# Will this change to a Trainium2 kernel pass its check?

The kernel runs 3 model parts in a row (whispe, codegen350, persimmon) on the 8 cores of one Trainium2 chip. It is written with Tile and Bass and kept as a source tree under src/, which a build step joins into one file. The check builds it, runs it in the instruction-level simulator with the race detector on, and compares the outputs with a reference. The source before the change passes.

## The change

~~~diff
--- a/src/codegen350/order.py
+++ b/src/codegen350/order.py
@@ -23,6 +23,8 @@
     before_out.send(K, 1)
     ffn.up(K, 1, 0)
     ffn.gelu(K, 1, 0)
+    for k in (2, 3):
+        fuse.chunk(K, k)
     K.pe.wait_ge(K.sem.rr, 4)
     K.pe.wait_ge(K.sem.ve, 2)
     scores.score_half(K, HEADS, 3, 1, 0)
--- a/src/common/scores.py
+++ b/src/common/scores.py
@@ -26,7 +26,7 @@
     q0, out = 256 * b + 128 * T, m.bank(A.score_banks[h], 2)
     K.pe.wait_ge(*(gate or (S.mx, u - 1)))
     for k0, k1 in ((0, 512), (512, A.keys)):
-        ins = K.pe.matmul(out[:, k0:k1], lhsT=m.qn[heads(h), q0 : q0 + 128], rhs=m.kn[heads(h), k0:k1], start=True, stop=True)
+        ins = K.pe.matmul(out[:, k0:k1], lhsT=m.qa[:, h, q0 : q0 + 128], rhs=m.ka[:, h, k0:k1], start=True, stop=True)
     ins.then_inc(S.sc, 1)
     K.dve.wait_ge(S.sc, u - 3)
     i = 2 * h + T
--- a/src/persimmon/loads.py
+++ b/src/persimmon/loads.py
@@ -1,7 +1,7 @@
 from src.common.kit import row
 from src.common.stream import gated
 from src.persimmon.config import DOWN
-BEHIND = {1: "r_h1", 5: "r_h2", 9: "r_h4", 29: "r_h5"}
+BEHIND = {0: "r_h1", 4: "r_h4", 29: "r_h5"}
 def loads(K):
     S, m, w = K.sem, K.mem, lambda n: K.ins["persimmon_" + n]
     wu = w("w_up").rearrange("(f j p u) n -> p (f j) u n", f=2, j=4, u=2)
--- a/src/whispe/order.py
+++ b/src/whispe/order.py
@@ -37,11 +37,13 @@
     K.pe.wait_ge(K.sem.hevv, 4)
     first_scores.part(K, 1)
     K.pe.wait_ge(K.sem.qe, 9)
+    K.pe.wait_ge(K.sem.aug, 12)
     scores.score_unit(K, HEADS, 1, 1, 0, 0, (K.sem.hev, 20))
     scores.score_unit(K, HEADS, 1, 1, 0, 1, (K.sem.mp, 3))
+    consts.warm(K, 4, 6)
     scores.maxima_row(K, HEADS, 0, 0)
     vectors.later_vectors(K)
-    K.pe.wait_ge(K.sem.aug, 12)
+    consts.warm(K, 7, 6)
 def stats(K, b):
     for i in (2 * b, 2 * b + 1):
         norm_in.stats(K, i)
@@ -108,8 +110,6 @@
         ffn.up(K, 1, m)
         if m == 0:
             quadnorm.turn(K, 2, 2)
-        if m % 2:
-            fuse.chunk(K, m // 2)
     tables.widen(K)
     ffn.down_first(K, 1)
     out.add(K, 0)
@@ -126,7 +126,7 @@
         if m == 1:
             quadnorm.turn(K, 3, 0)
         if m % 2:
-            fuse.chunk(K, 2 + m // 2)
+            fuse.chunk(K, m // 2)
     ffn.down_first(K, 2)
     out.add(K, 1)
     next_norm.read(K, 1)
~~~

## Review

The diff alters four files: it moves one PE wait, adds consts.warm calls, swaps qn/kn for qa/ka in score_unit, changes BEHIND and moves fuse.chunk. Starting from the whispe/order.py hunks, what order does each engine follow around score_unit, warm and fuse.chunk there?

~~~text
$ cat -n src/whispe/order.py | sed -n '1,80p'
1	from src.codegen350 import norm as next_norm
2	from src.codegen350 import tables
3	from src.common import consts, exchange, quadnorm, scores, softmax, vectors
4	from src.persimmon import fuse
5	from src.whispe import ffn, first_scores, norm_in, oproj, out, qkv
6	from src.whispe.config import HEADS
7	def heads(K):
8	    K.act.preload_act_table_set("exp_and_others")
9	    keep_columns = vectors.first_columns(K)
10	    consts.warm(K, 44, 6)
11	    stats(K, 0)
12	    for i in (0, 1):
13	        norm_in.normalize(K, i)
14	        norm_in.turn(K, i)
15	    keep_columns()
16	    consts.warm(K, 12, 6)
17	    stats(K, 1)
18	    norm_in.gain(K, 0)
19	    for i in (2, 3):
20	        norm_in.normalize(K, i)
21	        norm_in.turn(K, i)
22	    stats(K, 2)
23	    qkv.project(K, 0)
24	    norm_in.gain(K, 1)
25	    keep(K, 0)
26	    for i in (4, 5):
27	        norm_in.normalize(K, i)
28	        norm_in.turn(K, i)
29	    qkv.project(K, 1)
30	    norm_in.gain(K, 2)
31	    keep(K, 1)
32	    qkv.project_qk(K, 2)
33	    first_scores.part(K, 0)
34	    qkv.project_v(K, 2)
35	    keep(K, 2)
36	    exchange.hello(K)
37	    K.pe.wait_ge(K.sem.hevv, 4)
38	    first_scores.part(K, 1)
39	    K.pe.wait_ge(K.sem.qe, 9)
40	    scores.score_unit(K, HEADS, 1, 1, 0, 0, (K.sem.hev, 20))
41	    scores.score_unit(K, HEADS, 1, 1, 0, 1, (K.sem.mp, 3))
42	    scores.maxima_row(K, HEADS, 0, 0)
43	    vectors.later_vectors(K)
44	    K.pe.wait_ge(K.sem.aug, 12)
45	def stats(K, b):
46	    for i in (2 * b, 2 * b + 1):
47	        norm_in.stats(K, i)
48	def keep(K, b):
49	    for x in range(3):
50	        qkv.keep(K, b, x)
51	def rounds(K):
52	    unit = lambda r, T, h: scores.score_unit(K, HEADS, r, r, T, h)
53	    between = {
54	        0: lambda: unit(1, 1, 0),
55	        1: lambda: unit(1, 1, 1),
56	        2: lambda: unit(2, 0, 0),
57	        3: lambda: (K.pe.wait_ge(K.sem.colv, 2), scores.maxima_row(K, HEADS, 1, 1, bank=7)),
58	        5: lambda: unit(2, 0, 1),
59	        6: lambda: unit(2, 1, 0),
60	        7: lambda: unit(2, 1, 1),
61	        9: lambda: oproj.turn(K, 0),
62	        10: lambda: (scores.maxima_row(K, HEADS, 2, 2), vectors.quad_tables(K)),
63	        11: lambda: oproj.project(K, 0),
64	        15: lambda: (quadnorm.combine(K, 0), oproj.finish(K, 0)),
65	    }
66	    piece = lambda n: softmax.piece(K, HEADS, n // 6, n // 6, n % 6)
67	    values = lambda n: softmax.values(K, HEADS, n // 6, n // 6, n % 6)
68	    piece(0)
69	    piece(1)
70	    for n in range(18):
71	        first = n and n % 6 == 0
72	        if not first:
73	            values(n)
74	        if n % 6 == 5:
75	            if n == 5:
76	                exchange.wait_hello(K)
77	            oproj.deal_mix(K, n // 6)
78	        ahead = n not in (10, 11)
79	        if ahead and n < 16:
80	            piece(n + 2)
~~~

With the diff, those lines place the moved aug wait ahead of score_unit at line 40, after first_scores.part and the hevv and qe waits. Following the diff's names aug, qa, ka, qn, kn, warm and r_h1: where is each allocated, written, incremented and waited on across src/?

~~~text
$ grep -rnE '(\baug\b|\bqa\b|\bka\b|\bqn\b|\bkn\b|def warm|score_unit)' src
src/common/arena.py:42:    ("qn", [128, 768], BF), ("kn", [128, 768], BF), ("qa", [128, 2, 768], BF), ("ka", [128, 2, 768], BF), ("v", [128, 6, 2, 65], BF),
src/common/consts.py:23:    for t, eng in ((m.ka, nc.gpsimd), (m.qa, nc.vector)):
src/common/consts.py:25:    nc.gpsimd.memset(m.ka[64:65, :, :], 1.0)
src/common/consts.py:38:def warm(K, n, bank):
src/common/scores.py:12:            ins = K.pe.matmul(out[h][:, k0:k1], lhsT=m.qn[heads(h), q0 : q0 + 128], rhs=m.kn[heads(h), k0:k1], start=True, stop=not A.causal or k1 < top)
src/common/scores.py:24:def score_unit(K, A, r, b, T, h, gate=None):
src/common/scores.py:29:        ins = K.pe.matmul(out[:, k0:k1], lhsT=m.qn[heads(h), q0 : q0 + 128], rhs=m.kn[heads(h), k0:k1], start=True, stop=True)
src/common/scores.py:44:    K.act.copy(out=m.qa[64:65, :, block(b)], in_=out.rearrange("o (h q) -> o h q", h=2)).then_inc(S.mq, 1)
src/common/sems.py:4:    q qe aug
src/common/softmax.py:13:        ins = K.pe.matmul(bank[:, at : 256 * h + 256], lhsT=m.ka[:, h, 128 * k : 128 * k + 128], rhs=m.qa[:, h, 256 * b + f : 256 * b + 256], start=True, stop=not diagonal)
src/whispe/order.py:40:    scores.score_unit(K, HEADS, 1, 1, 0, 0, (K.sem.hev, 20))
src/whispe/order.py:41:    scores.score_unit(K, HEADS, 1, 1, 0, 1, (K.sem.mp, 3))
src/whispe/order.py:44:    K.pe.wait_ge(K.sem.aug, 12)
src/whispe/order.py:52:    unit = lambda r, T, h: scores.score_unit(K, HEADS, r, r, T, h)
src/whispe/first_scores.py:14:                m.bank(BANKS[T][h])[:, 0 : k1 - k0], lhsT=m.qn[heads(h), 128 * T : 128 * T + 128], rhs=m.kn[heads(h), k0:k1], start=True, stop=True
src/whispe/qkv.py:40:    dst, apart = ((m.qn, m.qa), (m.kn, m.ka))[x]
src/whispe/qkv.py:51:        K.pool.tensor_copy(out=apart[0:64, h, block(b)], in_=dst[heads(h), block(b)]).then_inc(S.aug, 1)
src/persimmon/norm.py:7:    K.pool.wait_ge(K.sem.aug, 20)
src/codegen350/tables.py:6:    K.pool.wait_ge(S.aug, AUG0)
src/codegen350/qkv.py:40:        K.pool.wait_ge(S.aug, AUG0 + 4)
src/codegen350/qkv.py:51:        K.dve.tensor_tensor(out=(m.qn, m.kn)[x][:, block(b)], in0=m.turn_1[:, x, :], in1=m.turn_2[:, x, :], op=ALU.add).then_inc(S.rr, 1)
src/codegen350/qkv.py:53:    for x, (src, dst) in enumerate(((m.qn, m.qa), (m.kn, m.ka))):
src/codegen350/qkv.py:56:            K.pool.tensor_copy(out=dst[0:64, h, block(b)], in_=src[heads(h), block(b)]).then_inc(S.aug, 1)
src/codegen350/qkv.py:69:    K.pe.wait_ge(K.sem.aug, AUG0 + 8)
~~~

The grep shows score_unit is called only from whispe/order.py, qa and ka filled by K.pool.tensor_copy at whispe/qkv.py:51 with an aug increment, and row 64 of qa written at scores.py:44. From the scores.py hunk: which waits, banks and counters do score_unit and maxima_row use, and what row count does the matmul contract?

~~~text
$ cat -n src/common/scores.py | sed -n '1,50p'
1	from src.common.kit import ALU, AX, BF, block, heads
2	def score_half(K, A, r, b, T, banks=None, after=None):
3	    S, m, banks = K.sem, K.mem, banks or A.score_banks
4	    q0 = 256 * b + 128 * T
5	    top = q0 + 128 if A.causal else A.keys
6	    out = [m.bank(banks[h], 2 if A.keys > 512 else 1) for h in range(2)]
7	    K.pe.wait_ge(S.mx, 4 * r + 2 * T if after is None else after)
8	    spans = [(k, min(top, k + 512)) for k in range(0, top, 512)]
9	    for k0, k1 in spans:
10	        for h in range(2):
11	            last = not A.causal and k1 == top
12	            ins = K.pe.matmul(out[h][:, k0:k1], lhsT=m.qn[heads(h), q0 : q0 + 128], rhs=m.kn[heads(h), k0:k1], start=True, stop=not A.causal or k1 < top)
13	            if last:
14	                ins.then_inc(S.sc, 1)
15	    if A.causal:
16	        for h in range(2):
17	            K.pe.matmul(out[h][:, q0:top], lhsT=m.ident[:], rhs=m.mask_qk[:], start=False, stop=True).then_inc(S.sc, 1)
18	    K.dve.wait_ge(S.sc, 4 * r + 2 * T - 2)
19	    width = 1024 if A.keys > 512 else 512
20	    step = (banks[1] - banks[0]) * 512 // width
21	    first = banks[0] * 512 // width
22	    both = m.psum[:].rearrange("q (x k) -> q x k", k=width)[:, first : first + step + 1 : step, 0:top]
23	    K.dve.tensor_reduce(out=m.mcol[:, r % 2, T::2], in_=both, axis=AX.X, op=ALU.max, negate=True).then_inc(S.mx, 2)
24	def score_unit(K, A, r, b, T, h, gate=None):
25	    S, m, u = K.sem, K.mem, 4 * r + 2 * T + h
26	    q0, out = 256 * b + 128 * T, m.bank(A.score_banks[h], 2)
27	    K.pe.wait_ge(*(gate or (S.mx, u - 1)))
28	    for k0, k1 in ((0, 512), (512, A.keys)):
29	        ins = K.pe.matmul(out[:, k0:k1], lhsT=m.qn[heads(h), q0 : q0 + 128], rhs=m.kn[heads(h), k0:k1], start=True, stop=True)
30	    ins.then_inc(S.sc, 1)
31	    K.dve.wait_ge(S.sc, u - 3)
32	    i = 2 * h + T
33	    K.dve.tensor_reduce(out=m.mcol[:, r % 2, i : i + 1], in_=out[:, 0 : A.keys], axis=AX.X, op=ALU.max, negate=True).then_inc(S.mx, 1)
34	def maxima_row(K, A, r, b, bank=None):
35	    S, m, n = K.sem, K.mem, A.piece0[r]
36	    out = m.bank(4 + n % 2 if bank is None else bank).bitcast(BF)[64:65, 0:512]
37	    K.pe.wait_ge(S.mx, 4 * r + 4)
38	    if n >= 2 and bank is None:
39	        K.pe.wait_ge(S.ex, n - 1)
40	    for i in range(4):
41	        ins = K.pe.transpose(out[:, 128 * i : 128 * i + 128], m.mcol[:, r % 2, i : i + 1], m.ident[:])
42	    ins.then_inc(S.mr, 1)
43	    K.act.wait_ge(S.mr, r + 1)
44	    K.act.copy(out=m.qa[64:65, :, block(b)], in_=out.rearrange("o (h q) -> o h q", h=2)).then_inc(S.mq, 1)
~~~

The grep pointed to consts.py:23-25 for the fill of ka and qa and to consts.py:38 for warm. What values and rows are filled there, with which semaphores, and which operands and PSUM region does warm(K, n, bank) use?

~~~text
$ cat -n src/common/consts.py | sed -n '1,45p'
1	from src.common.kit import ALU, AX, BF, F32, row, rows_of
2	def units(K):
3	    nc, m = K.nc, K.mem
4	    nc.gpsimd.memset(m.ident[:], 1.0)
5	    nc.gpsimd.affine_select(out=m.ident[:], in_=m.ident[:], pattern=[[-1, 128]], compare_op=ALU.is_equal, fill=0.0, base=0, channel_multiplier=1)
6	    nc.vector.memset(m.ones[:], 1.0)
7	    nc.vector.memset(m.half[:], -0.5)
8	    nc.vector.memset(m.sel[:], 0.0)
9	    nc.vector.tensor_reduce(out=m.s16[:], in_=m.ident[:].rearrange("k (r p) -> k p r", r=8), axis=AX.X, op=ALU.add)
10	    for T in range(2):
11	        nc.vector.tensor_copy(out=m.sel[:, T, 16 * T : 16 * T + 16], in_=m.s16[:])
12	    nc.vector.tensor_reduce(out=m.s32[:], in_=m.ident[:].rearrange("k (j t) -> k t j", j=4), axis=AX.X, op=ALU.add)
13	    for j in range(4):
14	        nc.vector.tensor_scalar(out=m.quad[:, j, :], in0=m.s32[:], scalar1=0.25, scalar2=None, op0=ALU.mult)
15	def masks(K):
16	    nc, m = K.nc, K.mem
17	    for mask, sign in ((m.mask_qk, 1), (m.mask_kq, -1)):
18	        nc.gpsimd.memset(mask[:], 0.0)
19	        nc.gpsimd.affine_select(out=mask[:], in_=mask[:], pattern=[[-sign, 128]], compare_op=ALU.is_ge, fill=-(2.0**100), base=0, channel_multiplier=sign)
20	    pairs, unit = (t[:].rearrange("k (i e) -> k i e", e=2) for t in (m.swap, m.ident))
21	    nc.vector.tensor_scalar(out=pairs[:, :, 0], in0=unit[:, :, 1], scalar1=-1.0, scalar2=None, op0=ALU.mult)
22	    nc.vector.tensor_copy(out=pairs[:, :, 1], in_=unit[:, :, 0])
23	    for t, eng in ((m.ka, nc.gpsimd), (m.qa, nc.vector)):
24	        eng.memset(t[64:128].rearrange("p h t -> p (h t)").bitcast(F32), 0.0)
25	    nc.gpsimd.memset(m.ka[64:65, :, :], 1.0)
26	    nc.gpsimd.memset(m.v[:, :, :, 64:65], 1.0)
27	    for a in range(4):
28	        rows = rows_of(a)
29	        unit = m.ident[rows, 32 * a : 32 * a + 4][0:4].unsqueeze(2).broadcast_to([4, 4, 32])
30	        nc.gpsimd.tensor_copy(out=m.spread[rows][0:4].rearrange("p (j t) -> p j t", j=4), in_=unit)
31	def first_vectors(K):
32	    nc, m, w = K.nc, K.mem, lambda n: K.ins["whispe_" + n]
33	    for at, n in ((0, "g_a"), (4, "b_a")):
34	        nc.scalar.dma_start(out=m.veca[at : at + 4, :], in_=w(n).rearrange("(j c) -> j c", j=4))
35	    nc.scalar.dma_start(out=m.veca[8:9, 0:128], in_=row(w("b_q")))
36	    nc.scalar.dma_start(out=m.veca[8:9, 128:256], in_=row(w("b_k")))
37	    nc.scalar.dma_start(out=m.bv1[:], in_=row(w("b_v")))
38	def warm(K, n, bank):
39	    for _ in range(n):
40	        K.pe.matmul(K.mem.bank(bank)[:, 0:128], lhsT=K.mem.ident[:], rhs=K.mem.ident[:], start=True, stop=True)
~~~

consts.py:38-40 shows warm writes columns 0:128 of the given bank, and consts.py:24-25 zeroes rows 64:128 of qa and ka with row 64 of ka set to 1.0; scores.py:35-44 uses bank 4 plus parity for the maxima unless a bank is passed. Following bank from scores.py:26: which whispe and shared code places live PSUM data in bank 6?

~~~text
$ grep -rnE '(\bbank\(|BANKS|score_banks|\bbank=)' src
src/common/arena.py:65:    def bank(self, i, n=1):
src/common/consts.py:40:        K.pe.matmul(K.mem.bank(bank)[:, 0:128], lhsT=K.mem.ident[:], rhs=K.mem.ident[:], start=True, stop=True)
src/common/vectors.py:17:    out = K.mem.bank(7).bitcast(BF)
src/common/vectors.py:33:        K.pe.matmul(m.bank(a)[:, 0:256], lhsT=m.spread[rows_of(a)][0:4], rhs=m.vecq[rows_of(a)][0:4], start=True, stop=True).then_inc(S.tp4, 1)
src/common/vectors.py:36:        K.act.copy(out=m.tableq[:, a : a + 2, :], in_=m.bank(a, 2).rearrange("p (a c) -> p a c", a=2)[:, :, 0:256]).then_inc(S.tq4, 1)
src/common/fold.py:4:    S, m, out = K.sem, K.mem, K.mem.bank(6)[:, 0:256]
src/common/fold.py:19:    K.dve.tensor_tensor(out=m.y[:, f, :], in0=m.bank(6)[:, 0:256], in1=residual, op=ALU.add).then_inc(S.yq, 1)
src/common/quadnorm.py:5:    return K.mem.bank(7 if q in (0, 2) else 6)
src/common/ffn.py:4:    return K.mem.bank(t % 4 // 2)[:, 256 * (t % 2) : 256 * (t % 2) + 256]
src/common/ffn.py:22:            K.mem.bank(2 + d % 4), lhsT=l[:, 128 * T : 128 * T + 128], rhs=r[:, 512 * n : 512 * n + 512],
src/common/ffn.py:33:    (K.act.copy if T == 0 else K.dve.tensor_copy)(out=dst, in_=K.mem.bank(2 + d % 4)).then_inc((S.ea, S.ev)[T], 1)
src/common/scores.py:3:    S, m, banks = K.sem, K.mem, banks or A.score_banks
src/common/scores.py:6:    out = [m.bank(banks[h], 2 if A.keys > 512 else 1) for h in range(2)]
src/common/scores.py:26:    q0, out = 256 * b + 128 * T, m.bank(A.score_banks[h], 2)
src/common/scores.py:34:def maxima_row(K, A, r, b, bank=None):
src/common/scores.py:36:    out = m.bank(4 + n % 2 if bank is None else bank).bitcast(BF)[64:65, 0:512]
src/common/softmax.py:5:    bank = m.bank(4 + n % 2)
src/common/softmax.py:24:    bank = m.bank(A.mix_bank)
src/common/softmax.py:41:    rows = m.bank(A.mix_bank)[:, 0:260].rearrange("q (g c) -> q g c", g=4)
src/common/heads.py:7:    score_banks: tuple
src/whispe/config.py:4:HEADS = Attention(keys=768, causal=False, piece0={0: 0, 1: 6, 2: 12}, score_banks=(0, 2), mix_bank=6)
src/whispe/norm_in.py:23:    return K.mem.bank(2 * (b % 2), 2).bitcast(BF).rearrange("p (c t) -> p c t", c=8)
src/whispe/order.py:57:        3: lambda: (K.pe.wait_ge(K.sem.colv, 2), scores.maxima_row(K, HEADS, 1, 1, bank=7)),
src/whispe/first_scores.py:2:BANKS = ((2, 3), (5, 7))
src/whispe/first_scores.py:14:                m.bank(BANKS[T][h])[:, 0 : k1 - k0], lhsT=m.qn[heads(h), 128 * T : 128 * T + 128], rhs=m.kn[heads(h), k0:k1], start=True, stop=True
src/whispe/first_scores.py:19:        a, b = BANKS[T]
src/whispe/qkv.py:6:    return K.mem.bank(4 + b % 2)
src/whispe/qkv.py:8:    return K.mem.bank(6 + b % 2)[:, 0:256]
src/persimmon/fuse.py:35:                    m.bank(n)[32 * g : 32 * g + 32], lhsT=m.bcol[:, c, :], rhs=m.wu3[:, c, 512 * n : 512 * n + 512], start=s == 0, stop=s == 3
src/persimmon/fuse.py:40:        K.act.copy(out=m.brow[:, 512 * n : 512 * n + 512], in_=m.bank(n)).then_inc(S.be, 1)
src/persimmon/fuse.py:42:    S, m, out = K.sem, K.mem, K.mem.bank(7)[:, 0:8]
src/persimmon/out.py:8:    S, m, out = K.sem, K.mem, K.mem.bank(6 + n % 2)[:, 0:128]
src/codegen350/config.py:6:HEADS = Attention(keys=512, causal=True, piece0={3: 18, 4: 22}, score_banks=(2, 3), mix_bank=7)
src/codegen350/tables.py:17:    out = m.bank(7).bitcast(BF)
src/codegen350/order.py:50:    scores.maxima_row(K, HEADS, 4, 0, bank=0)
src/codegen350/ffn.py:21:    out = m.bank(HEADS.mix_bank).bitcast(BF)[:, 640:896]
src/codegen350/qkv.py:15:    outs = (m.bank(2)[:, 0:256], m.bank(2)[:, 256:512], m.bank(3)[:, 0:256])
src/codegen350/qkv.py:30:        K.act.copy(out=m.turn_q[:, x, :], in_=m.bank(2)[:, 256 * x : 256 * x + 256]).then_inc(S.rq, 1)
src/codegen350/qkv.py:32:    K.act.copy(out=m.turn_v[:], in_=m.bank(3)[:, 0:256]).then_inc(S.vt, 1)
src/codegen350/qkv.py:44:        K.pe.matmul(m.bank(4 + x)[:, 0:256], lhsT=m.swap[:], rhs=m.turn_q[:, x, :], start=True, stop=True).then_inc(S.sw, 1)
(42 lines in all)
~~~

The earlier grep pointed to whispe/first_scores.py:14, which writes BANKS[T][h] from qn and kn ahead of the added warm. Which banks does it fill, who drains them, and which of sc, mp and mx does that drain count towards the gate (mp, 3) at order.py:41?

~~~text
$ cat -n src/whispe/first_scores.py | sed -n '1,40p'
1	from src.common.kit import ALU, AX, heads
2	BANKS = ((2, 3), (5, 7))
3	def part(K, part):
4	    S, m = K.sem, K.mem
5	    k0, k1 = ((0, 512), (512, 768))[part]
6	    K.pe.wait_ge(S.qe, (6, 8)[part])
7	    if part == 0:
8	        K.pe.wait_ge(S.hev, 16)
9	    for T in range(2):
10	        if part:
11	            K.pe.wait_ge(S.mp, T + 1)
12	        for h in range(2):
13	            ins = K.pe.matmul(
14	                m.bank(BANKS[T][h])[:, 0 : k1 - k0], lhsT=m.qn[heads(h), 128 * T : 128 * T + 128], rhs=m.kn[heads(h), k0:k1], start=True, stop=True
15	            )
16	        ins.then_inc(S.sc0, 1)
17	    for T in range(2):
18	        K.dve.wait_ge(S.sc0, 2 * part + T + 1)
19	        a, b = BANKS[T]
20	        both = m.psum[:].rearrange("q (x k) -> q x k", k=512)[:, a : b + 1 : b - a, 0 : k1 - k0]
21	        out = m.mcol[:, 0, T::2] if part else m.mpart[:, T]
22	        K.dve.tensor_reduce(out=out, in_=both, axis=AX.X, op=ALU.max, negate=True).then_inc(S.mp, 1)
23	    if part:
24	        K.dve.wait_ge(S.mp, 4)
25	        cols = m.mcol[:, 0, :].rearrange("q (h T) -> q T h", h=2)
26	        K.dve.tensor_tensor(out=cols, in0=cols, in1=m.mpart[:], op=ALU.min).then_inc(S.mx, 4)
~~~

first_scores.py fills banks 2, 3, 5 and 7 and drains them with DVE counts in mp, then mx; config.py:4 gives score_banks 0 and 2 of two banks each, and whispe/qkv.py:8 puts a tile in bank 6 for even b, where both warms write. Who drains that tile, and who feeds hevv, hev, qe and aug?

~~~text
$ cat -n src/whispe/qkv.py | sed -n '1,60p'
1	from src.common.kit import ACT, block, halves_first, heads
2	from src.common.stream import landed
3	from src.whispe.config import load
4	from src.whispe.norm_in import wait_chunk
5	def bank_qk(K, b):
6	    return K.mem.bank(4 + b % 2)
7	def bank_v(K, b):
8	    return K.mem.bank(6 + b % 2)[:, 0:256]
9	def project(K, b):
10	    project_qk(K, b)
11	    project_v(K, b)
12	def project_qk(K, b):
13	    S, m, o = K.sem, K.mem, bank_qk(K, b)
14	    if b == 2:
15	        K.pe.wait_ge(S.qe, 3)
16	    for x, (w, name) in enumerate(((m.wq1, "wq"), (m.wk1, "wk"))):
17	        K.pe.wait_ge(*landed(K, load(name)))
18	        for c in range(8):
19	            if x == 0:
20	                wait_chunk(K, b, c)
21	            ins = K.pe.matmul(o[:, 256 * x : 256 * x + 256], lhsT=w[:, c, :], rhs=m.h1[:, c, block(b)], start=c == 0, stop=c == 7)
22	        ins.then_inc(S.q, 1)
23	def project_v(K, b):
24	    S, m = K.sem, K.mem
25	    K.pe.wait_ge(*landed(K, load("wv")))
26	    if b == 1:
27	        K.pe.wait_ge(S.colv, 1)
28	    for T in range(2):
29	        out, at = bank_v(K, b)[:, 128 * T : 128 * T + 128], 256 * b + 128 * T
30	        K.pe.matmul(out, lhsT=m.ones[0:1, 0:128], rhs=m.bv1[:], start=True, stop=False)
31	        for c in range(8):
32	            ins = K.pe.matmul(out, lhsT=m.h1[:, c, at : at + 128], rhs=m.wv1[:, c, :], start=False, stop=c == 7)
33	    ins.then_inc(S.q, 1)
34	def keep(K, b, x):
35	    S, m = K.sem, K.mem
36	    K.act.wait_ge(S.q, 3 * b + max(x + 1, 2))
37	    if x == 2:
38	        K.act.copy(out=m.v[:, 2 * b : 2 * b + 2, :, 0:64], in_=bank_v(K, b).rearrange("p (T h c) -> p T h c", T=2, h=2)).then_inc(S.qe, 1)
39	        return
40	    dst, apart = ((m.qn, m.qa), (m.kn, m.ka))[x]
41	    bias = m.cola[:, 2 + x, 8:9]
42	    out = dst[:, block(b)]
43	    src = bank_qk(K, b)[:, 256 * x : 256 * x + 256]
44	    if x == 0:
45	        out, src = halves_first(out), src.rearrange("q (s T p) -> q s T p", s=8, T=2)
46	    K.act.activation(out=out, in_=src, func=ACT.Identity, bias=bias).then_inc(S.qe, 1)
47	    if b == 0:
48	        K.pool.wait_ge(S.pw1, 6)
49	    K.pool.wait_ge(S.qe, 3 * b + x + 1)
50	    for h in range(2):
51	        K.pool.tensor_copy(out=apart[0:64, h, block(b)], in_=dst[heads(h), block(b)]).then_inc(S.aug, 1)
~~~

whispe/qkv.py:38 empties bank 6 for b=2 on ACT with the ninth qe, and order.py:39 waits for it ahead of both warms; lines 49-51 give aug on Pool from those qe. From the persimmon/loads.py hunk: what does BEHIND key and which gate does each load lose or move to?

~~~text
$ cat -n src/persimmon/loads.py | sed -n '1,60p'
1	from src.common.kit import row
2	from src.common.stream import gated
3	from src.persimmon.config import DOWN
4	BEHIND = {1: "r_h1", 5: "r_h2", 9: "r_h4", 29: "r_h5"}
5	def loads(K):
6	    S, m, w = K.sem, K.mem, lambda n: K.ins["persimmon_" + n]
7	    wu = w("w_up").rearrange("(f j p u) n -> p (f j) u n", f=2, j=4, u=2)
8	    wd = w("w_down").rearrange("(k p) n -> p k n", p=128)
9	    out = [
10	        *[(m.wu3[:, c], wu[:, c // 2, c % 2]) for low in range(8) for c in (low, low + 8)],
11	        *[
12	            (m.wd3[:, k, cols], wd[:, k, cols], (S.fu, 8) if k < 2 else (S.q, 9) if k < 6 else (S.zp, 3))
13	            for k in DOWN for cols in (slice(0, 1024), slice(1024, 2048))
14	        ],
15	        (m.bd3[:], row(w("b_down")), (S.dn, 12)),
16	    ]
17	    return gated(K, out, BEHIND)
~~~

persimmon/fuse.py is unread but for the lines of the bank grep, which showed it at banks n (lines 35 and 40) and at bank 7 (line 42). From the moved fuse.chunk hunks: which waits, banks and loaded tiles does each chunk use, and who counts them?

~~~text
$ cat -n src/persimmon/fuse.py | sed -n '1,60p'
1	from src.common.kit import ACT, ALU
2	from src.common.stream import landed
3	from src.persimmon.config import load
4	GAIN, BIAS, UP = 8, 16, 4
5	def chunk(K, c):
6	    S, m = K.sem, K.mem
7	    j, u = divmod(c, 2)
8	    K.act.wait_ge(*landed(K, load(f"wu{8 + c}")))
9	    if c >= 2:
10	        K.act.wait_ge(S.fu, c - 1)
11	    tmp = m.tmp3[:, c % 2, :]
12	    K.act.activation(out=tmp, in_=m.wu3[:, 8 + c, :], func=ACT.Copy, scale=m.colb[:, u, GAIN + 4 + j : GAIN + 5 + j]).then_inc(S.fa, 1)
13	    K.dve.wait_ge(*landed(K, load(f"wu{c}")))
14	    if c == 0:
15	        K.dve.wait_ge(S.zp, 3)
16	    K.dve.wait_ge(S.fa, c + 1)
17	    g0 = m.colb[:, u, GAIN + j : GAIN + j + 1]
18	    K.dve.scalar_tensor_tensor(out=m.w3[:, c, :], in0=m.wu3[:, c, :], scalar=g0, in1=tmp, op0=ALU.mult, op1=ALU.add).then_inc(S.fu, 1)
19	def columns(K):
20	    m = K.mem
21	    src = m.colb[:, 0:2, BIAS : BIAS + 8].rearrange("p u r -> p r u").unsqueeze(3).broadcast_to([128, 8, 2, 32])
22	    K.dve.tensor_copy(out=m.bcol[:].rearrange("p (r u) x -> p r u x", u=2), in_=src).then_inc(K.sem.bc, 1)
23	def bias_rows(K):
24	    S, m = K.sem, K.mem
25	    K.pe.wait_ge(S.bc, 1)
26	    K.pe.wait_ge(S.mq, 5)
27	    K.pe.wait_ge(S.ge, 20)
28	    for n in range(2):
29	        for s in range(4):
30	            for g in range(4):
31	                c = 4 * s + g
32	                if n == 0:
33	                    K.pe.wait_ge(*landed(K, load(f"wu{c}")))
34	                ins = K.pe.matmul(
35	                    m.bank(n)[32 * g : 32 * g + 32], lhsT=m.bcol[:, c, :], rhs=m.wu3[:, c, 512 * n : 512 * n + 512], start=s == 0, stop=s == 3
36	                )
37	        ins.then_inc(S.br, 1)
38	    for n in range(2):
39	        K.act.wait_ge(S.br, n + 1)
40	        K.act.copy(out=m.brow[:, 512 * n : 512 * n + 512], in_=m.bank(n)).then_inc(S.be, 1)
41	def bias_sum(K):
42	    S, m, out = K.sem, K.mem, K.mem.bank(7)[:, 0:8]
43	    K.pe.wait_ge(S.be, 2)
44	    for t in range(8):
45	        ins = K.pe.matmul(out[:, t : t + 1], lhsT=m.brow[:, 128 * t : 128 * t + 128], rhs=m.ones[:, 0:1], start=True, stop=True)
46	    ins.then_inc(S.bs, 1)
47	    K.dve.wait_ge(S.bs, 1)
48	    up = m.colb[:, 2:4, UP : UP + 4].rearrange("p v r -> p r v")
49	    K.dve.scalar_tensor_tensor(
50	        out=m.bup3[:].rearrange("p (r v) -> p r v", v=2), in0=out.rearrange("p (r v) -> p r v", v=2), scalar=1.0 / 32, in1=up, op0=ALU.mult, op1=ALU.add
51	    ).then_inc(S.bu, 1)
~~~

arena.py:42 places qa and ka, and arena.py:65 defines bank. From arena.py: which tiles lie where, so that a load moved by the BEHIND change may fall on a live tile?

~~~text
$ cat -n src/common/arena.py | sed -n '1,80p'
1	from math import prod
2	from concourse import mybir
3	from src.common.kit import BF, F32
4	BASE, TOP = 16512, 229344
5	def lay(at, *rows):
6	    plan = {}
7	    for name, shape, dtype in rows:
8	        plan[name] = (shape, dtype, at)
9	        at += (prod(shape[1:]) * (4 if dtype == F32 else 2) + 31) // 32 * 32
10	    return plan, at
11	A, END_A = lay(
12	    BASE,
13	    ("x", [128, 6, 1024], BF), ("h1", [128, 8, 768], BF),
14	    ("wq1", [128, 8, 128], BF), ("wk1", [128, 8, 128], BF), ("wv1", [128, 8, 128], BF),
15	    ("bv1", [1, 128], BF), ("bo1", [1, 1024], BF),
16	)
17	A2, _ = lay(BASE, ("tmp3", [128, 2, 1024], BF), ("wide", [128, 2, 4, 128], BF))
18	A3, END_A3 = lay(BASE, ("wd3", [128, 8, 2048], BF))
19	B, END_B = lay(END_A, ("wo1", [128, 8, 1024], BF), ("wu1", [128, 8, 512], BF), ("wd1", [128, 4, 1024], BF))
20	B2, END_B2 = lay(
21	    END_A,
22	    ("w3", [128, 8, 1024], BF),
23	    ("turn_q", [128, 2, 256], BF), ("turn_1", [128, 2, 256], F32), ("turn_2", [128, 2, 256], F32), ("turn_v", [128, 256], BF),
24	    ("relu3", [128, 4, 256], F32), ("bd3", [1, 2048], BF), ("brow", [128, 1024], BF),
25	)
26	C, END_C = lay(
27	    END_B,
28	    ("wq2", [128, 8, 128], BF), ("wk2", [128, 8, 128], BF), ("wv2", [128, 8, 128], BF),
29	    ("wo2", [128, 1024], BF), ("wu2", [128, 8, 512], BF), ("wd2", [128, 4, 1024], BF),
30	)
31	D, END_D = lay(END_C, ("wu3", [128, 16, 1024], BF))
32	E, END_E = lay(
33	    END_D,
34	    ("ident", [128, 128], BF), ("ones", [128, 128], BF), ("sel", [128, 2, 32], BF),
35	    ("quad", [128, 4, 32], F32), ("mask_qk", [128, 128], BF), ("mask_kq", [128, 128], BF),
36	    ("swap", [128, 128], BF), ("s16", [128, 16], F32), ("s32", [128, 32], F32), ("half", [128, 1], F32),
37	    ("veca", [9, 256], BF), ("vecb", [24, 256], BF), ("cola", [128, 4, 9], F32), ("colb", [128, 4, 24], F32),
38	    ("bd12", [33, 1024], BF),
39	    ("vecq", [128, 256], BF), ("spread", [128, 128], BF), ("tableq", [128, 4, 256], BF),
40	    ("cos", [128, 512], BF), ("sin", [128, 512], BF), ("rcos", [128, 4, 16], BF), ("rsin", [128, 4, 16], BF),
41	    ("stat1", [128, 6, 2, 6], F32), ("mv1", [128, 6, 2], F32), ("rstd1", [128, 6], F32),
42	    ("qn", [128, 768], BF), ("kn", [128, 768], BF), ("qa", [128, 2, 768], BF), ("ka", [128, 2, 768], BF), ("v", [128, 6, 2, 65], BF),
43	    ("mcol", [128, 2, 4], BF), ("mpart", [128, 2, 2], BF), ("pT", [128, 4, 2, 256], BF), ("rsum", [128, 4], F32),
44	    ("mix", [128, 5, 2, 128], BF), ("mixT", [128, 2, 256], BF), ("mixg", [32, 3, 8, 128], BF), ("mixgT", [128, 2, 8, 32], BF), ("xq", [128, 3, 256], BF), ("z", [128, 3, 256], F32),
45	    ("stat", [128, 6, 6], F32), ("mv", [128, 6, 2], F32), ("var", [128, 6], F32), ("rstd", [128, 6], F32),
46	    ("cent", [128, 2, 256], F32), ("hq", [128, 2, 256], BF), ("hT", [128, 6, 256], BF),
47	    ("every", [128, 3, 8, 256], BF), ("hid", [128, 2, 4, 256], BF), ("part", [128, 2, 2, 1024], BF), ("pe", [128, 3, 2, 1024], BF),
48	    ("y", [128, 5, 256], BF), ("y3", [128, 4, 128], BF),
49	)
50	E1, _ = lay(E["mixg"][2], ("bcol", [128, 16, 32], BF), ("bup3", [128, 8], F32))
51	PRELUDE = ("s16", "s32")
52	assert A3["wd3"][2] + 6 * 4096 <= A["wq1"][2]
53	assert END_A3 <= END_A and END_B2 <= END_B and END_E <= TOP, (END_A3 - END_A, END_B2 - END_B, END_E - TOP)
54	class Arena:
55	    def __init__(self, nc, stack):
56	        stack.enter_context(nc.sbuf_tensor("arena", [128, TOP - BASE], mybir.dt.uint8))
57	        self.psum = stack.enter_context(nc.psum_tensor("banks", [128, 8 * 512], F32))
58	        self.placed = []
59	        for plan in (A, A2, A3, B, B2, C, D, E, E1):
60	            for name, (shape, dtype, at) in plan.items():
61	                t = nc.alloc_sbuf_tensor_at(name, shape, dtype, offset=at)
62	                setattr(self, name, t)
63	                if name not in PRELUDE:
64	                    self.placed.append(t)
65	    def bank(self, i, n=1):
66	        return self.psum[:, 512 * i : 512 * (i + n)]
~~~

loads.py:10 orders wu0, wu8, wu1, wu9, so the changed BEHIND puts indices 4 to 7, the tiles of chunks 2 and 3, behind r_h4, where BEHIND had r_h1 at 1, r_h2 at 5 and r_h4 at 9; arena.py lays w3 on wo1, and fuse.py:14-15 waits zp 3. From the codegen350/order.py hunk: what precedes the moved chunks, and where do chunks 4 onward and the fourth exchange stand?

~~~text
$ cat -n src/codegen350/order.py | sed -n '1,80p'
1	from src.codegen350 import ffn, out, qkv
2	from src.codegen350.config import HEADS
3	from src.common import exchange, quadnorm, scores, softmax
4	from src.persimmon import fuse
5	from src.persimmon import norm as next_norm
6	from src.whispe import order as before
7	from src.whispe import out as before_out
8	def layer(K):
9	    qkv.project(K, 0, range(1))
10	    quadnorm.turn(K, 4, 1)
11	    qkv.project(K, 0, range(1, 3))
12	    qkv.take(K, 0)
13	    qkv.rotate(K, 0)
14	    qkv.turn_values(K, 0)
15	    ffn.up(K, 0, 0)
16	    ffn.gelu(K, 0, 0)
17	    K.pool.wait_ge(*quadnorm.arrived(K, 4))
18	    before.deal(K, 2)
19	    K.pe.wait_ge(K.sem.rq, 2)
20	    K.pe.wait_ge(K.sem.ve, 1)
21	    heads(K, 1)
22	    before_out.send(K, 0)
23	    before_out.send(K, 1)
24	    ffn.up(K, 1, 0)
25	    ffn.gelu(K, 1, 0)
26	    K.pe.wait_ge(K.sem.rr, 4)
27	    K.pe.wait_ge(K.sem.ve, 2)
28	    scores.score_half(K, HEADS, 3, 1, 0)
29	    ffn.up(K, 1, 1)
30	    ffn.gelu(K, 1, 1)
31	    K.act.preload_act_table_set("exp_and_others")
32	    scores.score_half(K, HEADS, 3, 1, 1)
33	    ffn.up(K, 0, 1, tiles=(0,))
34	    scores.maxima_row(K, HEADS, 3, 1)
35	    ffn.up(K, 0, 1, tiles=(1,))
36	    qkv.wait_heads(K)
37	    softmax.piece(K, HEADS, 3, 1, 0)
38	    softmax.piece(K, HEADS, 3, 1, 1)
39	    K.pe.wait_ge(K.sem.ge, 18)
40	    K.pe.wait_ge(K.sem.hs, 5)
41	    scores.score_half(K, HEADS, 4, 0, 0, banks=(0, 6))
42	    softmax.piece(K, HEADS, 3, 1, 2)
43	    softmax.values(K, HEADS, 3, 1, 0)
44	    softmax.piece(K, HEADS, 3, 1, 3)
45	    softmax.values(K, HEADS, 3, 1, 1)
46	    scores.score_half(K, HEADS, 4, 0, 1, banks=(0, 6))
47	    softmax.values(K, HEADS, 3, 1, 2)
48	    softmax.values(K, HEADS, 3, 1, 3)
49	    ffn.mixed(K, 1)
50	    scores.maxima_row(K, HEADS, 4, 0, bank=0)
51	    ffn.down_first(K, 1, range(1))
52	    ffn.turn_mix(K, 1)
53	    ffn.down_first(K, 1, range(1, 2))
54	    softmax.piece(K, HEADS, 4, 0, 0)
55	    softmax.piece(K, HEADS, 4, 0, 1)
56	    pieces(K, 1)
57	    before_out.add(K, 2)
58	    for k in (4, 5):
59	        fuse.chunk(K, k)
60	    K.pool.wait_ge(K.sem.r_p[3][1], exchange.HERE)
61	    before_out.send(K, 2)
62	    softmax.values(K, HEADS, 4, 0, 0)
63	    softmax.values(K, HEADS, 4, 0, 1)
64	    ffn.mixed(K, 0)
65	    ffn.gelu(K, 0, 1)
66	    ffn.down_first(K, 0, range(1))
67	    out.add(K, 1)
68	    next_norm.read(K)
69	    ffn.down_first(K, 0, range(1, 2))
70	    ffn.turn_mix(K, 0)
71	    quadnorm.combine(K, 5)
72	    next_norm.finish(K)
73	    for T in range(2):
74	        ffn.down(K, 0, 0, T)
75	    quadnorm.turn(K, 5, 2)
76	    for T in range(2):
77	        ffn.down(K, 0, 1, T)
78	    for k in (6, 7):
79	        fuse.chunk(K, k)
80	    K.pool.wait_ge(*quadnorm.arrived(K, 5))
~~~

codegen350/order.py puts the moved chunks after quadnorm.arrived(K, 4) on Pool at line 17 and before chunks 4 and 5 at line 58. loads.py:17 and fuse.py:8 hand the order of loads to gated and landed in src/common/stream.py: how does gated use the BEHIND index, and which semaphore and count does landed give for each load?

~~~text
$ cat -n src/common/stream.py | sed -n '1,60p'
1	from src.common.exchange import HERE
2	from src.common.sems import RING
3	def stream(K, first, loads, depth=RING):
4	    ring = K.sem.ring
5	    for k, (dst, src, *gates) in enumerate(loads, first):
6	        for gate in gates:
7	            K.sp.wait_ge(*gate)
8	        if k >= RING:
9	            K.sp.wait_ge(ring[k % RING], 16 * (k // RING))
10	        if k >= depth and depth < RING:
11	            K.sp.wait_ge(ring[(k - depth) % RING], 16 * ((k - depth) // RING + 1))
12	        K.sp.dma_start(out=dst, in_=src).then_inc(ring[k % RING], 16)
13	def gated(K, loads, behind):
14	    for at, name in behind.items():
15	        loads[at] = (*loads[at], (getattr(K.sem, name), HERE))
16	    return loads
17	def landed(K, k):
18	    return K.sem.ring[k % RING], 16 * (k // RING + 1)
19	def by_chunk(ap):
20	    return ap.rearrange("(j p u) n -> p j u n", j=4, u=2)
21	def chunked(t):
22	    return t.rearrange("p (j u) n -> p j u n", u=2)
~~~

stream.py:3-18 shows that gated adds one SP wait at a load index, while landed and the ring counts depend on the index alone. The counts stay valid; the likely arrival of r_h4 and the caller of consts.masks remain unread. Does the changed kernel pass the check?

## Verdict

1. score_unit now reads qa/ka over 128 rows. consts.py:23-25 zeroes rows 64:128, then sets ka row 64 to 1.0, so scores keep their value while qa row 64 is zero. scores.py:37-44 writes it per block, after mx; order.py:54-62 puts the units of rounds 1 and 2 before their maxima_row.
2. whispe/qkv.py:49-51 gives 3 blocks x 2 tensors x 2 heads = 12 aug; the moved wait precedes both early units. These copies need qe from ACT, not those units, so no cycle shows. The caller of masks was unread: likely earlier than DVE's mp, which PE awaits.
3. Both warms write bank 6. Its block-2 values are drained by ACT (qkv.py:38) with the ninth qe, awaited at order.py:39. Units use banks 0-3, maxima_row bank 4.
4. BEHIND only adds SP waits (stream.py:13-16); ring counts follow the index (lines 8-9, 17-18). wu3 has its own region D.
5. The greatest risk: chunks 2 and 3 need indices 4-7, now behind r_h4. They stand after codegen350/order.py:17, where Pool awaits quadnorm.arrived(K, 4), and turn 4 is at line 10. r_h4 is likely that arrival; its sender was unread, so this stays open but weighs little.
6. Chunks 0 and 1 run later; fuse.py:9-16 keeps zp 3, fa and fu, so the w3 over wo1 and tmp3 reuse stay guarded.

Forecast: passes.

## The check

~~~text
tile_stack_whispe_codegen350_persimmon.py: 40 modules, 1480 lines
Relative error of output 0 in the simulator: 3.332e-03
Relative error of output 1 in the simulator: 4.742e-03
Relative error of output 2 in the simulator: 5.692e-03
1 passed
~~~

## What the pass rests on

The check passed with all three outputs within tolerance. The moved aug wait is the one count of Pool's copies that stands before the new reads of qa and ka at scores.py:29 in the order read. From order.py:37-41: which engines increment hev and hevv, and could those waits cover Pool's copies at whispe/qkv.py:51 without aug?

~~~text
$ grep -rnE '\bhevv?\b|consts\.masks|\bmasks\(|S\.aug|sem\.aug' src
src/schedule.py:17:    consts.masks(K)
src/common/consts.py:15:def masks(K):
src/common/sems.py:3:    st pw1 nrm tr hev hevv
src/whispe/norm_in.py:28:        K.pe.wait_ge(S.hev, 8)
src/whispe/norm_in.py:45:            K.dve.tensor_scalar(out=out, in0=src, scalar1=g, scalar2=bias, op0=ALU.mult, op1=ALU.add).then_inc(S.hevv, 1)
src/whispe/norm_in.py:47:            K.act.activation(out=out, in_=src, func=ACT.Identity, scale=g, bias=bias).then_inc(S.hev, 1)
src/whispe/norm_in.py:50:        K.pe.wait_ge(K.sem.hev, 8 * b + c + 1)
src/whispe/norm_in.py:52:        K.pe.wait_ge(K.sem.hevv, c - 3)
src/whispe/norm_in.py:54:        K.pe.wait_ge(K.sem.hev, 16 + c + 1)
src/whispe/order.py:37:    K.pe.wait_ge(K.sem.hevv, 4)
src/whispe/order.py:40:    K.pe.wait_ge(K.sem.aug, 12)
src/whispe/order.py:41:    scores.score_unit(K, HEADS, 1, 1, 0, 0, (K.sem.hev, 20))
src/whispe/first_scores.py:8:        K.pe.wait_ge(S.hev, 16)
src/whispe/qkv.py:51:        K.pool.tensor_copy(out=apart[0:64, h, block(b)], in_=dst[heads(h), block(b)]).then_inc(S.aug, 1)
src/persimmon/norm.py:7:    K.pool.wait_ge(K.sem.aug, 20)
src/codegen350/tables.py:6:    K.pool.wait_ge(S.aug, AUG0)
src/codegen350/qkv.py:40:        K.pool.wait_ge(S.aug, AUG0 + 4)
src/codegen350/qkv.py:56:            K.pool.tensor_copy(out=dst[0:64, h, block(b)], in_=src[heads(h), block(b)]).then_inc(S.aug, 1)
src/codegen350/qkv.py:69:    K.pe.wait_ge(K.sem.aug, AUG0 + 8)
~~~

The grep answers in part: hev is incremented on ACT (norm_in.py:47), hevv on DVE (line 45), and no line of it has ACT or DVE wait for aug, so likely neither reports the Pool copies counted by aug at qkv.py:51. What does the check report when the aug wait follows the two early units instead of preceding them?

The aug wait at whispe/order.py:40 orders the Pool copies of qn and kn into qa and ka (whispe/qkv.py:51) before PE reads all 768 ka columns and 128 columns of block 1 of qa in the first two score_unit calls. The waits left there count ACT (qe, hev) and DVE (hevv, mp) work. With the aug wait moved behind those units, the block-2 copies into ka are unordered with the reads, and PE may read ka columns that Pool has not yet written.

~~~diff
--- a/src/whispe/order.py
+++ b/src/whispe/order.py
@@ -37,13 +37,13 @@
     K.pe.wait_ge(K.sem.hevv, 4)
     first_scores.part(K, 1)
     K.pe.wait_ge(K.sem.qe, 9)
-    K.pe.wait_ge(K.sem.aug, 12)
     scores.score_unit(K, HEADS, 1, 1, 0, 0, (K.sem.hev, 20))
     scores.score_unit(K, HEADS, 1, 1, 0, 1, (K.sem.mp, 3))
     consts.warm(K, 4, 6)
     scores.maxima_row(K, HEADS, 0, 0)
     vectors.later_vectors(K)
     consts.warm(K, 7, 6)
+    K.pe.wait_ge(K.sem.aug, 12)
 def stats(K, b):
     for i in (2 * b, 2 * b + 1):
         norm_in.stats(K, i)
~~~

The check fails in the simulator on the read of ka by PE in score_unit at scores.py:29: a race condition against the Pool tensor_copy at whispe/qkv.py:51, or an uninitialized read if the copy is late.

~~~text
tile_stack_whispe_codegen350_persimmon.py: 40 modules, 1480 lines
E   concourse.bass_interp.WorkerRaceCondition: Worker process crashed during simulation: 1 (exit code 1), 2 (exit code 1), 3 (exit code 1), 4 (exit code 1), 5 (exit code 1), 6 (exit code 1), 7 (exit code 1), 8 (exit code 1)
E   Worker 1 raised bass_rust.RaceCondition: Single-core race (core 0)
E   READ(timed_kernel/ka_150) without proper synchronization with prior op WRITE(timed_kernel/ka_150) which is Pool instruction #28, but this READ is only synchronized with Pool instructions through #25.
E   Prior Instruction I-617 :  PL TensorCopy wait:S[qe]>=2 out=[dt.bfloat16@timed_kernel/ka_150_set:[[1536, 64], [1, 256]]] in=[dt.bfloat16@timed_kernel/kn_148_set:[[768, 64], [1, 256]]]  update:S[aug]++1 layer=timed_kernel
E   Current Instruction I-798 :  PE Matmult wait:S[Pool_88]>=8 out=[dt.float32@banks_set:[[4096, 128], [1, 512]]] in=[dt.bfloat16@timed_kernel/ka_150_set:[[1536, 128], [1, 512]], dt.bfloat16@timed_kernel/qa_149_set+256:[[1536, 128], [1, 128]]] start_tensor_calc=True stop_tensor_calc=True tile_size=(128, 128) tile_position=(0, 0)  layer=timed_kernel
E   Prior WRITE AP: PhysicalAccessPattern(ap=[[1536, 64], [1, 256]], offset=0, dtype=dt.bfloat16, dynamic_ap_info=None, memref='timed_kernel/ka_150', memsetref='timed_kernel/ka_150_set', shape_register=None, bass_ap=None)
E   Current READ AP: PhysicalAccessPattern(ap=[[1536, 128], [1, 512]], offset=0, dtype=dt.bfloat16, dynamic_ap_info=None, memref='timed_kernel/ka_150', memsetref='timed_kernel/ka_150_set', shape_register=None, bass_ap=None)
E   Shadow view of prior WRITE:323
E   Shadow view of current READ:413
E   Prior Instruction Traceback:
E     File "test_sim_stack_whispe_codegen350_persimmon.py", line 1161, in test_tile_stack_whispe_codegen350_persimmon
E       _rtest()
E     File "test_sim_stack_whispe_codegen350_persimmon.py", line 867, in test_tile_stack_whispe_codegen350_persimmon
E       _ret = tile_stack_whispe_codegen350_persimmon_kernel(tc, ins, outs)
E     File "src/main.py:24, in tile_stack_whispe_codegen350_persimmon_kernel
E       schedule__layers(K)
E     File "src/schedule.py:45, in schedule__layers
E       whispe_order__heads(K)
E     File "src/whispe/order.py:25, in whispe_order__heads
E       whispe_order__keep(K, 0)
E     File "src/whispe/order.py:52, in whispe_order__keep
E       whispe_qkv__keep(K, b, x)
E     File "src/whispe/qkv.py:51, in whispe_qkv__keep
E       K.pool.tensor_copy(out=apart[0:64, h, common_kit__block(b)], in_=dst[common_kit__heads(h), common_kit__block(b)]).then_inc(S.aug, 1)
E   Current Instruction Traceback:
E     File "test_sim_stack_whispe_codegen350_persimmon.py", line 1161, in test_tile_stack_whispe_codegen350_persimmon
E       _rtest()
E     File "test_sim_stack_whispe_codegen350_persimmon.py", line 867, in test_tile_stack_whispe_codegen350_persimmon
E       _ret = tile_stack_whispe_codegen350_persimmon_kernel(tc, ins, outs)
E     File "src/main.py:24, in tile_stack_whispe_codegen350_persimmon_kernel
E       schedule__layers(K)
E     File "src/schedule.py:45, in schedule__layers
E       whispe_order__heads(K)
E     File "src/whispe/order.py:40, in whispe_order__heads
E       common_scores__score_unit(K, whispe_config__HEADS, 1, 1, 0, 0, (K.sem.hev, 20))
E     File "src/common/scores.py:29, in common_scores__score_unit
E       ins = K.pe.matmul(out[:, k0:k1], lhsT=m.qa[:, h, q0 : q0 + 128], rhs=m.ka[:, h, k0:k1], start=True, stop=True)
E   caused by RuntimeError: in instruction I-798: OpDebugInfo(OpDebugInfoData { op_name: None, tensorizer_id: None, filename: Some("tile_stack_whispe_codegen350_persimmon.py"), lineno: Some(678), bass_funcname: Some("common_scores__score_unit"), kernel_name: Some("test_tile_stack_whispe_codegen350_persimmon:timed_kernel"), 
E   (The other workers' errors are in this exception's `raised`, and on stderr.)
1 failed
~~~

## Why

In the changed kernel, score_unit (src/common/scores.py:29) reads qa and ka on PE. Pool fills rows 0 to 63 of both tiles from qn and kn at src/whispe/qkv.py:51, each copy adding one to aug. PE's wait for aug 12, moved up in src/whispe/order.py, stands before those reads, and the check passed. With that wait alone moved to the end of heads, behind both early calls, the run raised RaceCondition: PE's read of ka was synchronized with Pool only through #25, while a block-0 copy into ka was #28. The runs do not isolate the BEHIND, fuse.chunk or warm edits. In the versions that passed, PE's wait for aug 12 stood ahead of whispe's first matmul on qa and ka; in the one that failed, it stood behind.

Read before the verdict: src/whispe/order.py:1-80, src/common/scores.py:1-50, src/common/consts.py:1-45, src/whispe/first_scores.py:1-40, src/whispe/qkv.py:1-60, src/persimmon/loads.py:1-60, src/persimmon/fuse.py:1-60, src/common/arena.py:1-80, src/codegen350/order.py:1-80, src/common/stream.py:1-60.
